# Will this change to a Trainium2 kernel pass its check?

The kernel runs 3 model parts in a row (bertb, ebf, cerebras) on the 8 cores of one Trainium2 chip. It is written with Tile and Bass and kept as a source tree under src/, which a build step joins into one file. The check builds it, runs it in the instruction-level simulator with the race detector on, and compares the outputs with a reference. The source before the change passes.

## The change

~~~diff
--- a/src/bertb/ffn.py
+++ b/src/bertb/ffn.py
@@ -15,9 +15,8 @@
     for name in ("recv", "x1T", "hidT"):
         k.nc.gpsimd.memset(k.t[name][:, :, LOC:], 0.0).then_inc(k.s.pool, 1)
     return n._replace(pool=n.pool + 4)
-def project(k, n):
+def residual(k):
     nc, s, t = k.nc, k.s, k.t
-    wo = [k.u[f"bertb_wo{h}"] for h in range(2)]
     nc.tensor.wait_ge(s.first["own"], 64)
     nc.tensor.wait_ge(s.first["rows0"], 32)
     nc.tensor.wait_ge(s.att["mx"], 2 * 16)
@@ -27,9 +26,12 @@
             part = slice(384 * b, 384 * b + 384)
             accumulate(nc, ps, [(t["ident"][0:rows, 0:m], t["own"][0:rows, i, part])], stop=False)
             accumulate(nc, ps, [(t["ones"][:, 0:m], t["rows0"][:, B_O + 384 * b : B_O + 384 * b + 384])], start=False, stop=False)
+def project(k, n):
+    nc, s, t = k.nc, k.s, k.t
+    wo = [k.u[f"bertb_wo{h}"] for h in range(2)]
     for w in wo:
         stream.arrived(nc.tensor, s, w)
-    warm(k, 1, 12)
+    warm(k, 5, 10)
     nc.tensor.wait_ge(s.rx["mix0a"], 16)
     nc.tensor.wait_ge(s.rx["mix0b"], 16)
     nc.tensor.wait_ge(s.pool, n.pool)
--- a/src/bertb/plan.py
+++ b/src/bertb/plan.py
@@ -41,7 +41,7 @@
         ("tmp1", [120, D], F32, 29952),
     ]
     return A.table(arena, A.WORK, A.END, first + over_xs + ffn)
-PE_PROJECT, PE_VEC, PE_ATTEND, PE_OUT, PE_NORM, PE_UP, PE_DOWN, PE_END = 0, 16, 19, 22, 24, 28, 52, 57
+PE_PROJECT, PE_ATTEND, PE_VEC, PE_OUT, PE_NORM, PE_UP, PE_DOWN, PE_END = 0, 16, 19, 22, 24, 28, 52, 57
 ATT = {"sc": 32, "mx": 32, "nm": 16, "rw": 16, "rc": 5, "st": 50, "ex": 50, "av": 50, "mv": 5}
 B_KQV, B_O, B_DOWN = 0, 576, 1344
 def units(ins):
--- /dev/null
+++ b/src/cerebras/fold.py
@@ -0,0 +1,47 @@
+from src.cerebras.plan import B_V
+from src.common import stream
+from src.common.mm import accumulate, cols
+from src.common.types import ALU
+from src.common.vec import column
+def bias_column(k, n):
+    b = column("cerebras_b_a")
+    k.nc.vector.tensor_copy(k.t["ba2"][:], k.t["vec"][:, b : b + 12]).then_inc(k.s.dve, 1)
+    return n._replace(dve=n.dve + 1)
+def keys_queries(k, n, bank):
+    nc, s, t = k.nc, k.s, k.t
+    nc.tensor.wait_ge(s.dve, n.dve)
+    for j, name in enumerate("qk"):
+        w = k.u[f"cerebras_{name}"]
+        stream.arrived(nc.tensor, s, w)
+        for a in range(2):
+            ps = k.arena.bank(bank, 128, 1, 2 * j + a)
+            op = accumulate(nc, ps, [(w.tensor[:, c, 128 * a : 128 * a + 128], t["ba2"][:, c : c + 1]) for c in range(12)])
+    op.then_inc(s.pe, 1)
+    nc.vector.wait_ge(s.pe, n.pe + 1)
+    bias = t["vec"][:, column("cerebras_b_q") : column("cerebras_b_k") + 2]
+    nc.vector.tensor_tensor(t["bqk2"][:], k.arena.bank(bank, 128, 4), bias, ALU.add).then_inc(s.dve, 1)
+    return n._replace(pe=n.pe + 1, dve=n.dve + 1)
+def values(k, n, bank):
+    nc, s, t = k.nc, k.s, k.t
+    w = k.u["cerebras_v"]
+    stream.arrived(nc.tensor, s, w)
+    row = k.arena.bank(bank, 1, 256)
+    accumulate(nc, row, [(t["ba2"][:, c : c + 1], w.tensor[:, c, :]) for c in range(12)]).then_inc(s.pe, 1)
+    nc.vector.wait_ge(s.first["row2"], 64)
+    nc.vector.wait_ge(s.pe, n.pe + 1)
+    b_v = t["rows2"][0:1, B_V : B_V + 256]
+    nc.vector.tensor_tensor(b_v, row, b_v, ALU.add).then_inc(s.dve, 1)
+    return n._replace(pe=n.pe + 1, dve=n.dve + 1)
+def weights(k, n, names, pe):
+    nc, s = k.nc, k.s
+    gain = cols(k.t["vec"], column("cerebras_g_a"), 12)
+    nc.vector.wait_ge(s.pe, pe)
+    for j, name in enumerate(names):
+        w, dve = k.u[f"cerebras_{name}"].tensor, n.dve + 12 * j
+        for c in range(6):
+            nc.vector.tensor_scalar(w[:, c], w[:, c], gain[c], None, ALU.mult).then_inc(s.dve, 1)
+        for c in range(6):
+            nc.vector.wait_ge(s.dve, dve + c + 1)
+            nc.vector.scalar_tensor_tensor(w[:, c], w[:, c + 6], gain[c + 6], w[:, c], ALU.mult, ALU.add).then_inc(s.dve, 1)
+    return n._replace(dve=n.dve + 12 * len(names))
+
--- a/src/cerebras/plan.py
+++ b/src/cerebras/plan.py
@@ -17,7 +17,9 @@
     return A.table(
         arena, A.WORK, A.END,
         [
-            ("hT", [128, 12, T], BF16, 0),
+            ("hx", [128, 6, T], BF16, 0),
+            ("ba2", [128, 12], BF16, 35488),
+            ("bqk2", [128, 4], F32, 35520),
             ("rows2", [128, 640], BF16, 9632),
             ("kc", [128, 2, T], BF16, 10912),
             ("qa2", [128, T], BF16, 11936),
@@ -50,7 +52,8 @@
         w = ins[f"cerebras_w_{name}"]
         a = w[:, bass.ds(pid % 2 * 256, 128)].rearrange("(k p) n -> p k n", p=128)
         b = w[:, 128:256].rearrange("(k p) n -> p k n", p=128)
-        out.append(Unit(f"cerebras_{name}", [128, 12, 256], [((heads, heads, slice(0, 128)), a), ((heads, heads, slice(128, 256)), b)], PE_PROJECT + 2 * i + 2))
+        parts = [((heads, heads, slice(0, 128)), a), ((heads, heads, slice(128, 256)), b)]
+        out.append(Unit(f"cerebras_{name}", [128, 12, 256], parts, PE_PROJECT + 2 * i + 2))
     rows = lambda name: ins[f"cerebras_w_{name}"][:, :].rearrange("(k p) n -> p k n", p=128)
     out.append(Unit("cerebras_o", [128, 12, COLS], by_chunks(rows("o"), 6), PE_NORM))
     for b in range(2):
--- a/src/cerebras/project.py
+++ b/src/cerebras/project.py
@@ -1,55 +1,42 @@
 from src.cerebras.config import SCALE, T
 from src.cerebras.plan import B_V
-from src.common import stream
 from src.common.mm import accumulate, cols, warm
 from src.common.types import ACT, ALU
-from src.common.vec import column
-def gains(k, n):
-    nc, s, t = k.nc, k.s, k.t
-    gain, bias = cols(t["vec"], column("cerebras_g_a"), 12), cols(t["vec"], column("cerebras_b_a"), 12)
-    nc.vector.wait_ge(s.rx["hand"], 16)
-    nc.scalar.wait_ge(s.rx["hand"], 16)
-    for c in range(12):
-        src = t["hand_all"][:, :, c % 6, :]
-        dst = t["hT"][:, c, :].rearrange("p (r q) -> p r q", r=8)
-        if c % 2:
-            nc.scalar.activation(out=dst, in_=src, func=ACT.Identity, bias=bias[c], scale=gain[c]).then_inc(s.act, 1)
-        else:
-            nc.vector.tensor_scalar(dst, src, gain[c], bias[c], ALU.mult, ALU.add).then_inc(s.dve, 1)
-    return n._replace(dve=n.dve + 6, act=n.act + 6)
-def transposed(k, n, name, bank):
-    nc, s, t = k.nc, k.s, k.t
-    w = k.u[f"cerebras_{name}"]
-    stream.arrived(nc.tensor, s, w)
+def transposed(k, name, bank):
+    w = k.u[f"cerebras_{name}"].tensor
     for a in range(2):
-        accumulate(nc, k.arena.bank(bank + a, 128, T), [(w.tensor[:, c, 128 * a : 128 * a + 128], t["hT"][:, c, :]) for c in range(12)]).then_inc(s.pe, 1)
+        pairs = [(w[:, c, 128 * a : 128 * a + 128], k.t["hand_all"][:, :, c, :]) for c in range(6)]
+        accumulate(k.nc, k.arena.bank(bank + a, 128, T), pairs).then_inc(k.s.pe, 1)
 def emit(k, n):
     nc, s, t = k.nc, k.s, k.t
-    warm(k, 7, 14)
+    bias = cols(t["bqk2"], 0, 4)
     nc.tensor.wait_ge(s.dve, n.dve)
     nc.tensor.wait_ge(s.act, n.act)
-    bk, bq = cols(t["vec"], column("cerebras_b_k"), 2), cols(t["vec"], column("cerebras_b_q"), 2)
-    transposed(k, n, "k", 1)
+    warm(k, 7, 10)
+    nc.tensor.wait_ge(s.rx["hand"], 16)
+    transposed(k, "k", 1)
+    nc.vector.wait_ge(s.rx["hand"], 16)
+    dst = t["hx"][:].rearrange("p c (r q) -> p c r q", r=8)
+    nc.vector.tensor_copy(dst, t["hand_all"][:].rearrange("p r c q -> p c r q")).then_inc(s.dve, 1)
     nc.vector.wait_ge(s.pe, n.pe + 1)
-    nc.vector.tensor_scalar(t["kc"][:, 0, :], k.arena.bank(1, 128, T), bk[0], None, ALU.add).then_inc(s.dve, 1)
+    nc.vector.tensor_scalar(t["kc"][:, 0, :], k.arena.bank(1, 128, T), bias[2], None, ALU.add).then_inc(s.dve, 1)
     nc.scalar.wait_ge(s.pe, n.pe + 2)
-    nc.scalar.activation(out=t["kc"][:, 1, :], in_=k.arena.bank(2, 128, T), func=ACT.Identity, bias=bk[1]).then_inc(s.act, 1)
-    transposed(k, n, "q", 3)
+    nc.scalar.activation(out=t["kc"][:, 1, :], in_=k.arena.bank(2, 128, T), func=ACT.Identity, bias=bias[3]).then_inc(s.act, 1)
+    transposed(k, "q", 3)
     nc.vector.wait_ge(s.pe, n.pe + 4)
-    nc.vector.tensor_scalar(t["qa2"][:], k.arena.bank(3, 128, T), bq[0], SCALE, ALU.add, ALU.mult).then_inc(s.dve, 1)
-    nc.vector.tensor_scalar(t["qb_raw"][:], k.arena.bank(4, 128, T), bq[1], SCALE, ALU.add, ALU.mult).then_inc(s.dve, 1)
-    nc.vector.wait_ge(s.dve, n.dve + 3)
+    nc.vector.tensor_scalar(t["qa2"][:], k.arena.bank(3, 128, T), bias[0], SCALE, ALU.add, ALU.mult).then_inc(s.dve, 1)
+    nc.vector.tensor_scalar(t["qb_raw"][:], k.arena.bank(4, 128, T), bias[1], SCALE, ALU.add, ALU.mult).then_inc(s.dve, 1)
+    nc.vector.wait_ge(s.dve, n.dve + 4)
     nc.vector.tensor_scalar(t["qb2"][:], t["qb_raw"][:, 0:128], t["par"][:, 1:2], None, ALU.mult).then_inc(s.dve, 1)
-    nc.vector.wait_ge(s.dve, n.dve + 4)
+    nc.vector.wait_ge(s.dve, n.dve + 5)
     nc.vector.scalar_tensor_tensor(t["qb2"][:], t["qb_raw"][:, 128:256], t["par"][:, 0:1], t["qb2"][:], ALU.mult, ALU.add).then_inc(s.dve, 1)
+    nc.tensor.wait_ge(s.dve, n.dve + 1)
     w = k.u["cerebras_v"]
-    stream.arrived(nc.tensor, s, w)
-    nc.tensor.wait_ge(s.first["row2"], 64)
     for i in range(2):
         ps = k.arena.bank(5 + i, 128, T)
         accumulate(nc, ps, [(t["ones"][:, 0:128], t["rows2"][:, B_V : B_V + 256])], stop=False)
-        accumulate(nc, ps, [(t["hT"][:, c, 128 * i : 128 * i + 128], w.tensor[:, c, :]) for c in range(12)], start=False).then_inc(s.pe, 1)
+        accumulate(nc, ps, [(t["hx"][:, c, 128 * i : 128 * i + 128], w.tensor[:, c, :]) for c in range(6)], start=False).then_inc(s.pe, 1)
         nc.scalar.wait_ge(s.pe, n.pe + 5 + i)
         nc.scalar.copy(t["vc"][:, i, :], ps).then_inc(s.act, 1)
-    return n._replace(pe=n.pe + 6, dve=n.dve + 5, act=n.act + 3)
+    return n._replace(pe=n.pe + 6, dve=n.dve + 6, act=n.act + 3)
 
--- a/src/ebf/hand.py
+++ b/src/ebf/hand.py
@@ -1,7 +1,7 @@
 from src.common import exchange, norm
-from src.common.mm import halves, warm
+from src.common.mm import halves
 from src.ebf.config import EPS
-def emit(k, n):
+def norm_rows(k, n):
     nc, s, t = k.nc, k.s, k.t
     m, x = 32, t["y1"][0:32, :]
     nc.gpsimd.wait_ge(s.tx, 96)
@@ -12,14 +12,18 @@
     nc.vector.wait_ge(s.act, n.act)
     norm.stats(nc, s, n.dve, n.pool, halves(x), t["stat"], m, 0, EPS, t["par"], shift=False)
     norm.apply(nc, s, n.dve + 3, n.pool + 2, t["xhat3"][:], x, t["stat"], m, 0)
-    warm(k, 1, 8)
-    nc.tensor.wait_ge(s.dve, n.dve + 4)
+    return n._replace(dve=n.dve + 4, pool=n.pool + 2)
+def send(k, n, dve):
+    nc, s, t = k.nc, k.s, k.t
+    m = 32
+    nc.tensor.wait_ge(s.dve, dve)
     for c in range(6):
         op = nc.tensor.transpose(k.arena.bank16(0, 128, m, m * c), t["xhat3"][:, 128 * c : 128 * c + 128], t["ident"][0:m, 0:m])
     op.then_inc(s.pe, 1)
     nc.vector.wait_ge(s.pe, n.pe + 1)
     nc.vector.tensor_copy(t["hand_own"][:].rearrange("p c q -> p (c q)"), k.arena.bank16(0, 128, 6 * m)).then_inc(s.dve, 1)
-    nc.gpsimd.wait_ge(s.dve, n.dve + 5)
-    exchange.gather(k, t["hand_all"][:].rearrange("p r c q -> p r (c q)"), t["hand_own"][:].rearrange("p c q -> p (c q)"), "hand", "R p f -> S p R f")
-    return n._replace(dve=n.dve + 5, pool=n.pool + 2, pe=n.pe + 1)
+    nc.gpsimd.wait_ge(s.dve, n.dve + 1)
+    to, mine = t["hand_all"][:].rearrange("p r c q -> p r (c q)"), t["hand_own"][:].rearrange("p c q -> p (c q)")
+    exchange.gather(k, to, mine, "hand", "R p f -> S p R f")
+    return n._replace(dve=n.dve + 1, pe=n.pe + 1)
 
--- a/src/ebf/mlp.py
+++ b/src/ebf/mlp.py
@@ -1,5 +1,5 @@
 from src.common import norm, stream, transpose
-from src.common.mm import accumulate, cols, halves, pair, warm
+from src.common.mm import accumulate, cols, halves, pair
 from src.common.types import ACT
 from src.common.vec import column
 from src.ebf.config import D, EPS, OWN
@@ -12,8 +12,10 @@
     norm.apply(nc, s, n.dve + 3, n.pool + 2, halves(t["xhat2"][:]), x, t["stat"], OWN, 0)
     nc.scalar.wait_ge(s.dve, n.dve + 4)
     nc.scalar.copy(halves(t["x2"][:]), x).then_inc(s.act, 1)
-    warm(k, 2, 8)
-    nc.tensor.wait_ge(s.dve, n.dve + 4)
+    return n._replace(dve=n.dve + 4, pool=n.pool + 2, act=n.act + 1)
+def turn(k, n, dve):
+    nc, s, t = k.nc, k.s, k.t
+    nc.tensor.wait_ge(s.dve, dve)
     transpose.to_psum(nc, s, k.arena, t["xhat2"], t["ident"], OWN, (0, 1))
     outs = [t["h2T"][:, c, :] for c in range(6)]
     gain, bias = cols(t["vec"], column("ebf_g_m"), 6), cols(t["vec"], column("ebf_b_m"), 6)
@@ -21,11 +23,11 @@
     transpose.out_dve(nc, s, k.arena, outs, gain, bias, OWN, 0)
     nc.scalar.wait_ge(s.pe, n.pe + 2)
     transpose.out_act(nc, s, k.arena, outs, gain, bias, OWN, 1)
-    return n._replace(dve=n.dve + 7, pool=n.pool + 2, act=n.act + 4, pe=n.pe + 2)
-def up(k, n):
+    return n._replace(dve=n.dve + 3, act=n.act + 3, pe=n.pe + 2)
+def up(k, n, dve):
     nc, s, t = k.nc, k.s, k.t
     bias = cols(t["vec"], column("ebf_b_mup"), 12)
-    nc.tensor.wait_ge(s.dve, n.dve)
+    nc.tensor.wait_ge(s.dve, dve)
     nc.tensor.wait_ge(s.act, n.act)
     for h in range(12):
         w = k.u[f"ebf_up{h // 6}"]
--- a/src/ebf/plan.py
+++ b/src/ebf/plan.py
@@ -14,10 +14,10 @@
 PE_PROJECT = PE_ATTEND + 7
 PE_MERGE = PE_PROJECT + 8
 PE_NORM_M = PE_MERGE + 4
-PE_UP = PE_NORM_M + 2
+PE_UP = PE_NORM_M + 3
 PE_DOWN = PE_UP + 12
 PE_HAND = PE_DOWN + 1
-PE_END = PE_HAND + 1
+PE_END = PE_HAND + 2
 B_V, B_MERGE, B_DOWN = 0, 768, 1536
 PB = 1552
 def tensors(arena):
--- a/src/schedule.py
+++ b/src/schedule.py
@@ -2,6 +2,7 @@
 from src.bertb import attend, ffn, load, norms, output, project
 from src.bertb import plan as bertb_plan
 from src.cerebras import attend as cer_attend
+from src.cerebras import fold
 from src.cerebras import load as cer_load
 from src.cerebras import mlp as cer_mlp
 from src.cerebras import out as cer_out
@@ -53,18 +54,19 @@
     n = project.frames(k, n)
     n = project.emit(k, n)
     n = project.half_of_b(k, n)
-    n = vec.transpose(nc, s, n, k.arena, t["vec_rows"], t["ident"], t["vec"], 0)
-    n = taps.gate(k, n)
     n = attend.emit(k, n)
     n = attend.send_a(k, n)
     attend.send_b(k)
     n = ffn.pads(k, n)
     load.late_sync(k)
     ebf_load.rows(k, n.pool)
-    n = taps.merge(k, n)
+    ffn.residual(k)
+    n = vec.transpose(nc, s, n, k.arena, t["vec_rows"], t["ident"], t["vec"], 1)
     n = ffn.project(k, n)
     stream.load(nc, s, [u for u in k.u.values() if bertb_plan.PE_OUT < u.after <= ebf_plan.PE_ATTEND])
     n = norms.norm_a(k, n)
+    n = taps.gate(k, n)
+    n = taps.merge(k, n)
     before_up = n
     ffn.up(k, n)
     n = ffn.down(k, before_up)
@@ -87,18 +89,26 @@
     stream.load(k.nc, k.s, [u for u in k.u.values() if u.after > ebf_plan.PE_ATTEND])
     n = merge.project(k, n)
     n = merge.emit(k, n)
+    n = fold.bias_column(k, n)
     n = mlp.norm_m(k, n)
+    normed = n.dve
+    n = fold.keys_queries(k, n, 3)
+    n = mlp.turn(k, n, normed)
     before_up = n
-    mlp.up(k, n)
-    n = mlp.down(k, before_up)
-    n = hand.emit(k, n)
+    mlp.up(k, n, n.dve)
+    n = fold.weights(k, n, "kq", ebf_plan.PE_NORM_M + 1)
+    n = mlp.down(k, before_up._replace(dve=n.dve))
+    n = hand.norm_rows(k, n)
+    normed = n.dve
+    n = fold.values(k, n, 1)
+    n = hand.send(k, n, normed)
+    n = fold.weights(k, n, "v", ebf_plan.PE_HAND + 1)
     ebf_output.send(k, n)
     exchange.collect(k, "out0", output.SENDS)
     return n
 def cerebras(k, n, pid):
     n = cer_load.masks(k, n)
     cer_load.residual(k, pid)
-    n = cer_project.gains(k, n)
     n = cer_project.emit(k, n)
     n = cer_attend.emit(k, n)
     n = cer_out.emit(k, n)
~~~

## Review

The change folds the Cerebras gain into the weights and its bias into the q, k and v biases, reorders the vector transpose and adds tiles. Which calls stand in which order in src/schedule.py before the change, and what sits between the moved calls?

~~~text
$ cat -n src/schedule.py | sed -n '1,80p'
1	from contextlib import ExitStack
2	from src.bertb import attend, ffn, load, norms, output, project
3	from src.bertb import plan as bertb_plan
4	from src.cerebras import attend as cer_attend
5	from src.cerebras import load as cer_load
6	from src.cerebras import mlp as cer_mlp
7	from src.cerebras import out as cer_out
8	from src.cerebras import output as cer_output
9	from src.cerebras import plan as cer_plan
10	from src.cerebras import project as cer_project
11	from src.common import arena as A
12	from src.common import consts, exchange, sems, stream, vec
13	from src.common.kernel import Kernel
14	from src.common.types import BF16, Counts
15	from src.ebf import attend as ebf_attend
16	from src.ebf import gate, hand, merge, mlp, norm_in, taps
17	from src.ebf import load as ebf_load
18	from src.ebf import output as ebf_output
19	from src.ebf import plan as ebf_plan
20	from src.ebf import project as ebf_project
21	def run(tc, ins, outs):
22	    nc = tc.nc
23	    with ExitStack() as stack:
24	        arena = A.Arena(nc, stack)
25	        t = consts.tensors(arena) | bertb_plan.tensors(arena) | ebf_plan.tensors(arena) | cer_plan.tensors(arena)
26	        shapes = {"y0": [1280, 768], "y1": [768, 768], "y1_all": [256, 768], "xpad": [264, 768], "pbpad": [12, ebf_plan.PB]}
27	        dram = {name: nc.dram_tensor(f"{name}_rows", shape, BF16) for name, shape in shapes.items()}
28	        pid = nc.sync.partition_id()
29	        units = stream.place(arena, bertb_plan.units(ins) + ebf_plan.units(ins, dram["pbpad"], pid) + cer_plan.units(ins, pid))
30	        k = Kernel(nc, sems.alloc(tc), t, units, arena, ins, dram)
31	        done = {(k.s.done, 1): [dram["y0"][:]], (k.s.done, 2): [dram["y1"][:]], (k.s.done, 3): [t["y2_all0"][:]]}
32	        rest = [x[:] for name, x in t.items() if name != "y2_all0"] + [u.tensor[:] for u in units.values()]
33	        done[k.s.done, 4] = rest + [arena.psum[:]] + [dram[x][:] for x in ("y1_all", "xpad", "pbpad")]
34	        with tc.tile_critical(name="stack", done=done):
35	            n = bertb(k, pid)
36	            n = ebf(k, n, pid)
37	            cerebras(k, n, pid)
38	        store(tc, outs, dram, t)
39	def bertb(k, pid):
40	    nc, s, t = k.nc, k.s, k.t
41	    n = Counts()
42	    consts.load_id(nc, s, t)
43	    load.first_act(k)
44	    load.first_sync(k)
45	    n = consts.emit(nc, s, n, t)
46	    load.first_pool(k)
47	    load.rows_sync(k)
48	    load.own_sync(k, pid)
49	    vec.load(nc, s, k.ins, t["vec_rows"])
50	    cer_load.columns(k, pid)
51	    ebf_load.position_bias(k)
52	    stream.load(nc, s, [u for u in k.u.values() if u.after <= bertb_plan.PE_OUT])
53	    n = project.frames(k, n)
54	    n = project.emit(k, n)
55	    n = project.half_of_b(k, n)
56	    n = vec.transpose(nc, s, n, k.arena, t["vec_rows"], t["ident"], t["vec"], 0)
57	    n = taps.gate(k, n)
58	    n = attend.emit(k, n)
59	    n = attend.send_a(k, n)
60	    attend.send_b(k)
61	    n = ffn.pads(k, n)
62	    load.late_sync(k)
63	    ebf_load.rows(k, n.pool)
64	    n = taps.merge(k, n)
65	    n = ffn.project(k, n)
66	    stream.load(nc, s, [u for u in k.u.values() if bertb_plan.PE_OUT < u.after <= ebf_plan.PE_ATTEND])
67	    n = norms.norm_a(k, n)
68	    before_up = n
69	    ffn.up(k, n)
70	    n = ffn.down(k, before_up)
71	    n = norms.norm_m1(k, n, bertb_plan.PE_END - 1)
72	    return taps.select(k, n)
73	def ebf(k, n, pid):
74	    n = norm_in.emit(k, n)
75	    n = ebf_project.keys(k, n)
76	    n = ebf_project.values(k, n)
77	    ebf_project.send(k, n)
78	    n = norms.norm_m0(k, n, bertb_plan.PE_END)
79	    output.send(k, n)
80	    n = gate.up(k, n)
~~~

The lines gave the order of bertb and the start of ebf: vec.transpose at 56, taps.gate at 57, taps.merge at 64, ffn.project at 65. What does ffn.py do in full: which banks, and which counts, do project, up and down use?

~~~text
$ cat -n src/bertb/ffn.py | sed -n '1,80p'
1	from src.bertb.config import LOC, WIDE
2	from src.bertb.plan import B_DOWN, B_O
3	from src.common import stream
4	from src.common.mm import accumulate, pair, warm
5	from src.common.types import ACT
6	from src.common.vec import column
7	COLS = (slice(0, 64), slice(64, WIDE))
8	ORDER = (1, 0)
9	def halves(k, i, bank):
10	    if i:
11	        return [pair(k.arena, bank, 128)[:, b] for b in range(2)]
12	    return [k.arena.bank(bank, 64, 384, row0=64 * b) for b in range(2)]
13	def pads(k, n):
14	    k.nc.gpsimd.memset(k.t["rows1"][:], 0.0).then_inc(k.s.pool, 1)
15	    for name in ("recv", "x1T", "hidT"):
16	        k.nc.gpsimd.memset(k.t[name][:, :, LOC:], 0.0).then_inc(k.s.pool, 1)
17	    return n._replace(pool=n.pool + 4)
18	def project(k, n):
19	    nc, s, t = k.nc, k.s, k.t
20	    wo = [k.u[f"bertb_wo{h}"] for h in range(2)]
21	    nc.tensor.wait_ge(s.first["own"], 64)
22	    nc.tensor.wait_ge(s.first["rows0"], 32)
23	    nc.tensor.wait_ge(s.att["mx"], 2 * 16)
24	    for i in ORDER:
25	        rows, m = ((64, 64), (120, 128))[i]
26	        for b, ps in enumerate(halves(k, i, 2 * i)):
27	            part = slice(384 * b, 384 * b + 384)
28	            accumulate(nc, ps, [(t["ident"][0:rows, 0:m], t["own"][0:rows, i, part])], stop=False)
29	            accumulate(nc, ps, [(t["ones"][:, 0:m], t["rows0"][:, B_O + 384 * b : B_O + 384 * b + 384])], start=False, stop=False)
30	    for w in wo:
31	        stream.arrived(nc.tensor, s, w)
32	    warm(k, 1, 12)
33	    nc.tensor.wait_ge(s.rx["mix0a"], 16)
34	    nc.tensor.wait_ge(s.rx["mix0b"], 16)
35	    nc.tensor.wait_ge(s.pool, n.pool)
36	    for i in ORDER:
37	        for r in range(8):
38	            for b, ps in enumerate(halves(k, i, 2 * i)):
39	                w = wo[r % 2].tensor[:, r // 2, 384 * b : 384 * b + 384]
40	                op = accumulate(nc, ps, [(t["recv"][:, r, COLS[i]], w)], start=False, stop=r == 7)
41	        op.then_inc(s.pe, 1)
42	    return n._replace(pe=n.pe + 2)
43	def up(k, n):
44	    nc, s, t = k.nc, k.s, k.t
45	    nc.tensor.wait_ge(s.dve, n.dve)
46	    nc.tensor.wait_ge(s.act, n.act)
47	    for h in range(24):
48	        w = k.u[f"bertb_up{h // 6}"]
49	        if h % 6 == 0:
50	            stream.arrived(nc.tensor, s, w)
51	        ps, free = k.arena.bank(h % 4, 128, LOC), (s.act, n.act + h - 3) if h >= 4 else None
52	        weights = lambda c: w.tensor[:, c, 128 * (h % 6) : 128 * (h % 6) + 128]
53	        accumulate(nc, ps, [(weights(c), t["x1T"][:, c, 0:LOC]) for c in range(6)], after=free).then_inc(s.pe, 1)
54	        nc.scalar.wait_ge(s.pe, n.pe + h + 1)
55	        bias = t["vec"][:, column("bertb_b_up") + h : column("bertb_b_up") + h + 1]
56	        nc.scalar.activation(out=t["hidT"][:, h, 0:LOC], in_=ps, func=ACT.Gelu_apprx_tanh, bias=bias).then_inc(s.act, 1)
57	    return n._replace(pe=n.pe + 24, act=n.act + 24)
58	def down(k, n):
59	    nc, s, t = k.nc, k.s, k.t
60	    for i in ORDER:
61	        m = (64, 128)[i]
62	        for b, ps in enumerate(halves(k, i, 4 + 2 * i)):
63	            bias = t["rows0"][:, B_DOWN + 384 * b : B_DOWN + 384 * b + 384]
64	            accumulate(nc, ps, [(t["ones"][:, 0:m], bias)], stop=False)
65	            for c in range(3):
66	                accumulate(nc, ps[:, 128 * c : 128 * c + 128], [(t["x1T"][:, 3 * b + c, COLS[i]], t["ident"][:])], start=False, stop=False)
67	    for h in range(24):
68	        w = k.u[f"bertb_down{h // 6}"]
69	        if h % 6 == 0:
70	            stream.arrived(nc.tensor, s, w)
71	        nc.tensor.wait_ge(s.act, n.act + h + 1)
72	        for i in ORDER:
73	            for b, ps in enumerate(halves(k, i, 4 + 2 * i)):
74	                op = accumulate(nc, ps, [(t["hidT"][:, h, COLS[i]], w.tensor[:, h % 6, 384 * b : 384 * b + 384])], start=False, stop=h == 23)
75	            if h == 23 or (h % 6 == 5 and i == ORDER[1]):
76	                op.then_inc(s.pe, 1)
77	    return n._replace(pe=n.pe + 29, act=n.act + 24)
~~~

After the change, ffn.project accumulates into banks 0, 2 and 3 while bank 1 is free of its groups (lines 9 to 12 and 26). What does attend.emit in src/bertb/attend.py wait on?

~~~text
$ cat -n src/bertb/attend.py | sed -n '68,147p'
68	    values, exps = k.t["vab"][:, i, "ab".index(head), :], k.t["pt"][:, e % RING, 0:nq]
69	    accumulate(
70	        nc, k.arena.bank(mix_bank(c), 128, nq), [(values, exps)], start=i == 0, stop=i == N_KEY - 1, after=(att["ex"], e + 1)
71	    ).then_inc(att["av"], 1)
72	def inverse(k, n, c):
73	    nc, s, att, t = k.nc, k.s, k.s.att, k.t
74	    nq = CHUNKS[c][2]
75	    nc.scalar.wait_ge(att["av"], N_KEY * (c + 1))
76	    if c:
77	        nc.scalar.wait_ge(att["mv"], c)
78	    nc.scalar.activation(out=t["rinv"][:, 0:nq], in_=k.arena.bank(mix_bank(c), 64, nq, row0=64), func=ACT.Ln).then_inc(s.act, 1)
79	    nc.scalar.wait_ge(s.act, n.act + 2 * c + 1)
80	    nc.scalar.activation(out=t["rinv"][:, 0:nq], in_=t["rinv"][:, 0:nq], func=ACT.Exp, scale=-1.0).then_inc(s.act, 1)
81	def mix(k, n, c):
82	    nc, s, att, t = k.nc, k.s, k.s.att, k.t
83	    head, q0, nq = CHUNKS[c]
84	    num, rinv = k.arena.bank(mix_bank(c), 64, nq), t["rinv"][:, 0:nq]
85	    nc.vector.wait_ge(s.act, n.act + 2 * c + 2)
86	    if head == "a":
87	        nc.vector.tensor_tensor(t["mixa"][:, q0 : q0 + nq], num, rinv, ALU.mult).then_inc(att["mv"], 1)
88	        return
89	    dve = n.dve + 2 * (c - 3)
90	    for half in range(2):
91	        nc.vector.tensor_scalar(t["kept"][:, half, 0:nq], rinv, t["par"][0:64, 1 - half : 2 - half], None, ALU.mult).then_inc(s.dve, 1)
92	    for half in range(2):
93	        nc.vector.wait_ge(s.dve, dve + 1 + half)
94	        out = t["send"][64:128]
95	        if q0 == 0:
96	            out, by = out[:, :, 32 * half : 32 * half + 32], lambda ap: ap.rearrange("p (r q) -> p r q", r=8)
97	        else:
98	            out = out[:, :, 64:].rearrange("p r (g q) -> p g r q", g=3)[:, :, :, 20 * half : 20 * half + 20]
99	            by = lambda ap: ap.rearrange("p (g r q) -> p g r q", g=3, r=8)
100	        op = nc.vector.tensor_tensor(out, by(num), by(t["kept"][:, half, 0:nq]), ALU.mult)
101	    op.then_inc(att["mv"], 1)
102	HALVES = [(c, u, half) for c in range(len(CHUNKS)) for u in range(len(units(c))) for half in range(2)]
103	EARLY = 8
104	def step(j):
105	    return (j - EARLY) * 27 // 20 if j < 28 else 2 * j - 28
106	def ahead(c, i):
107	    out = [(score, *HALVES[j]) for j in range(EARLY, len(HALVES)) if step(j) == N_KEY * c + i]
108	    if i >= 8 and c + 1 < len(CHUNKS):
109	        u = len(units(c + 1))
110	        out += [(turn, c + 1, j) for j in range(u) if (j == u - 1) == (i == 9)]
111	    return out
112	def run(k, item):
113	    item[0](k, *item[1:])
114	    if item[0] is score and item[3] == 1:
115	        negate(k, *item[1:3])
116	def emit(k, n):
117	    nc, s = k.nc, k.s
118	    nc.tensor.wait_ge(s.act, n.act)
119	    nc.tensor.wait_ge(s.dve, n.dve)
120	    nc.tensor.wait_ge(s.pool, 12)
121	    nc.scalar.preload_act_table_set("natural_log_exp_and_others")
122	    nc.scalar.wait_ge(s.pe, n.pe)
123	    nc.vector.wait_ge(s.pe, n.pe)
124	    nc.vector.memset(k.t["mixa"][:, T:], 0.0)
125	    for c in range(3):
126	        for half in HALVES[2 * c : 2 * c + 2]:
127	            run(k, (score, *half))
128	        project.values(k, n, c)
129	    turn(k, 0, 0)
130	    turn(k, 0, 1)
131	    row_copy(k, 0)
132	    for half in HALVES[6:EARLY]:
133	        run(k, (score, *half))
134	    nc.tensor.wait_ge(s.act, n.act + 3)
135	    n = n._replace(pe=n.pe + 3, act=n.act + 3)
136	    for c in range(len(CHUNKS)):
137	        turned(k, c, 0)
138	        turned(k, c, 1)
139	        for i in range(N_KEY):
140	            exponential(k, c, i)
141	            if i == 1 and c:
142	                inverse(k, n, c - 1)
143	                mix(k, n, c - 1)
144	            for item in ahead(c, i):
145	                run(k, item)
146	            product(k, c, i)
147	            if i + 2 < N_KEY:
~~~

attend.emit makes the tensor engine wait for s.dve at line 119 and for s.pool of 12 at line 120. What follows line 147 in src/bertb/attend.py: which last waits and counts do emit, send_a and send_b leave?

~~~text
$ cat -n src/bertb/attend.py | sed -n '146,185p'
146	            product(k, c, i)
147	            if i + 2 < N_KEY:
148	                turned(k, c, i + 2)
149	        if c + 1 < len(CHUNKS):
150	            row_copy(k, c + 1)
151	    inverse(k, n, c)
152	    mix(k, n, c)
153	    return n._replace(act=n.act + 2 * len(CHUNKS), dve=n.dve + 4)
154	def send_a(k, n):
155	    nc, s, t = k.nc, k.s, k.t
156	    nc.gpsimd.wait_ge(s.att["mv"], 3)
157	    nc.gpsimd.wait_ge(s.pool, n.pool)
158	    send = t["send"][0:64]
159	    nc.gpsimd.tensor_copy(send[:, :, 0:64], t["mixa"][:, 0:SEG0].rearrange("p (r q) -> p r q", r=8)).then_inc(s.pool, 1)
160	    segs = windows(t["mixa"], SEG0 - 4, 40).rearrange("p (g r) q -> p g r q", g=3)
161	    nc.gpsimd.tensor_copy(send[:, :, 64:].rearrange("p r (g q) -> p g r q", g=3), segs).then_inc(s.pool, 1)
162	    nc.gpsimd.wait_ge(s.pool, n.pool + 2)
163	    scatter(k, slice(0, 64), "mix0a")
164	    return n._replace(pool=n.pool + 2)
165	def send_b(k):
166	    k.nc.gpsimd.wait_ge(k.s.att["mv"], len(CHUNKS))
167	    scatter(k, slice(64, 128), "mix0b")
168	def scatter(k, rows, sem):
169	    t = k.t
170	    exchange.scatter(k, t["recv"][rows, :, 0:LOC], t["send"][rows].rearrange("p r q -> p (r q)"), sem, "R p (S f) -> S p R f")
~~~

The change puts vec.transpose behind ffn.residual, which waits for first own and rows0. What does vec.transpose in src/common/vec.py wait on, write and increment, and at what width of bank?

~~~text
$ cat -n src/common/vec.py | sed -n '1,70p'
1	from concourse import bass
2	COLUMNS = [
3	    ("bertb_b_up", 24), ("ebf_g_a", 6), ("ebf_b_a", 6), ("ebf_g_g", 6), ("ebf_b_g", 6), ("ebf_b_q", 6), ("ebf_b_k", 6),
4	    ("ebf_b_in", 24), ("ebf_b_o", 6), ("ebf_b_out", 6), ("bertb_g_a", 6), ("bertb_b_a", 6), ("ebf_g_m", 6), ("ebf_b_m", 6), (None, 8),
5	    ("ebf_g_s", 12), ("ebf_b_s", 12), ("ebf_taps", 84), ("ebf_b_mup", 12), (None, 8),
6	    ("ebf_merge_taps", 36), ("cerebras_g_a", 12), ("cerebras_b_a", 12), ("cerebras_g_m", 12), ("cerebras_b_m", 12),
7	    ("cerebras_b_q", 2), ("cerebras_b_k", 2), ("cerebras_b_up", 6), (None, 34),
8	]
9	BY_CORE = ("cerebras_b_q", "cerebras_b_k")
10	N_DMA = sum(name is not None for name, _ in COLUMNS) - len(BY_CORE)
11	def column(name):
12	    c = 0
13	    for other, n in COLUMNS:
14	        if other == name:
15	            return c
16	        c += n
17	    raise KeyError(name)
18	def load(nc, s, ins, rows):
19	    nc.sync.wait_ge(s.dve, 2)
20	    for name, n in COLUMNS:
21	        if name and name not in BY_CORE:
22	            c = column(name)
23	            nc.sync.dma_start(out=rows[c % 128 : c % 128 + n, c // 128, :], in_=bass.AP(ins[name], 0, [[128, n], [1, 128]])).then_inc(
24	                s.first["vec"], 16
25	            )
26	def transpose(nc, s, n, arena, rows, ident, vec, bank):
27	    nc.tensor.wait_ge(s.first["vec"], 16 * N_DMA)
28	    nc.tensor.wait_ge(s.first["vec2"], 64)
29	    for i in range(3):
30	        nc.tensor.transpose(arena.bank16(bank, 128, 128, 128 * i), rows[:, i, :], ident[:]).then_inc(s.pe, 1)
31	    nc.vector.wait_ge(s.pe, n.pe + 3)
32	    nc.vector.tensor_copy(vec[:], arena.bank16(bank, 128, 384)).then_inc(s.dve, 1)
33	    return n._replace(pe=n.pe + 3, dve=n.dve + 1)
~~~

src/common/vec.py line 30 raises s.pe by 3, and the vector engine now copies bank 1 to vec (line 32). In src/ebf/mlp.py, which banks do up and down take, and which waits cover bank 1 for fold.values and bank 3 for fold.keys_queries?

~~~text
$ cat -n src/ebf/mlp.py | sed -n '1,70p'
1	from src.common import norm, stream, transpose
2	from src.common.mm import accumulate, cols, halves, pair, warm
3	from src.common.types import ACT
4	from src.common.vec import column
5	from src.ebf.config import D, EPS, OWN
6	from src.ebf.plan import B_DOWN
7	def norm_m(k, n):
8	    nc, s, t = k.nc, k.s, k.t
9	    x = pair(k.arena, 4, OWN)
10	    nc.vector.wait_ge(s.pe, n.pe)
11	    norm.stats(nc, s, n.dve, n.pool, x, t["stat"], OWN, 0, EPS, t["par"], shift=False)
12	    norm.apply(nc, s, n.dve + 3, n.pool + 2, halves(t["xhat2"][:]), x, t["stat"], OWN, 0)
13	    nc.scalar.wait_ge(s.dve, n.dve + 4)
14	    nc.scalar.copy(halves(t["x2"][:]), x).then_inc(s.act, 1)
15	    warm(k, 2, 8)
16	    nc.tensor.wait_ge(s.dve, n.dve + 4)
17	    transpose.to_psum(nc, s, k.arena, t["xhat2"], t["ident"], OWN, (0, 1))
18	    outs = [t["h2T"][:, c, :] for c in range(6)]
19	    gain, bias = cols(t["vec"], column("ebf_g_m"), 6), cols(t["vec"], column("ebf_b_m"), 6)
20	    nc.vector.wait_ge(s.pe, n.pe + 1)
21	    transpose.out_dve(nc, s, k.arena, outs, gain, bias, OWN, 0)
22	    nc.scalar.wait_ge(s.pe, n.pe + 2)
23	    transpose.out_act(nc, s, k.arena, outs, gain, bias, OWN, 1)
24	    return n._replace(dve=n.dve + 7, pool=n.pool + 2, act=n.act + 4, pe=n.pe + 2)
25	def up(k, n):
26	    nc, s, t = k.nc, k.s, k.t
27	    bias = cols(t["vec"], column("ebf_b_mup"), 12)
28	    nc.tensor.wait_ge(s.dve, n.dve)
29	    nc.tensor.wait_ge(s.act, n.act)
30	    for h in range(12):
31	        w = k.u[f"ebf_up{h // 6}"]
32	        if h % 6 == 0:
33	            stream.arrived(nc.tensor, s, w)
34	        ps, free = k.arena.bank(h % 4, 128, OWN), (s.act, n.act + h - 3) if h >= 4 else None
35	        weights = lambda c: w.tensor[:, c, 128 * (h % 6) : 128 * (h % 6) + 128]
36	        accumulate(nc, ps, [(weights(c), t["h2T"][:, c, :]) for c in range(6)], after=free).then_inc(s.pe, 1)
37	        nc.scalar.wait_ge(s.pe, n.pe + h + 1)
38	        nc.scalar.activation(out=t["hid1T"][:, h, 0:OWN], in_=ps, func=ACT.Silu, bias=bias[h]).then_inc(s.act, 1)
39	    return n._replace(pe=n.pe + 12, act=n.act + 12)
40	def down(k, n):
41	    nc, s, t = k.nc, k.s, k.t
42	    for b in range(2):
43	        ps = pair(k.arena, 6, 128)[:, b]
44	        part = slice(384 * b, 384 * b + 384)
45	        accumulate(nc, ps, [(t["ident"][0:OWN, :], t["x2"][:, part])], stop=False)
46	        accumulate(nc, ps, [(t["ones"][:, 0:128], t["rows1"][:, B_DOWN + 384 * b : B_DOWN + 384 * b + 384])], start=False, stop=False)
47	    for h in range(12):
48	        w = k.u[f"ebf_down{h // 6}"]
49	        if h % 6 == 0:
50	            stream.arrived(nc.tensor, s, w)
51	        nc.tensor.wait_ge(s.act, n.act + h + 1)
52	        for b in range(2):
53	            op = accumulate(nc, pair(k.arena, 6, 128)[:, b], [(t["hid1T"][:, h, :], w.tensor[:, h % 6, 384 * b : 384 * b + 384])], start=False, stop=h == 11)
54	    op.then_inc(s.pe, 1)
55	    n = n._replace(pe=n.pe + 12, act=n.act + 12)
56	    nc.vector.wait_ge(s.pe, n.pe + 1)
57	    nc.vector.tensor_copy(t["y1"][:, 0:384], pair(k.arena, 6, OWN)[:, 0]).then_inc(s.dve, 1)
58	    nc.scalar.wait_ge(s.pe, n.pe + 1)
59	    nc.scalar.copy(t["y1"][:, 384:], pair(k.arena, 6, OWN)[:, 1]).then_inc(s.act, 1)
60	    return n._replace(pe=n.pe + 1, dve=n.dve + 1, act=n.act + 1)
~~~

In src/ebf/mlp.py up uses banks 0 to 3 and down waits s.act for all twelve reads (line 51) before fold.values takes bank 1; up waits n.dve, which includes the bqk2 read of bank 3. In src/bertb/norms.py, does norm_a write bank 1 only after the vec copy?

~~~text
$ cat -n src/bertb/norms.py | sed -n '1,75p'
1	from src.bertb.config import EPS
2	from src.common import norm, transpose
3	from src.common.mm import cols, halves, pair, warm
4	from src.common.types import ALU
5	from src.common.vec import column
6	def stats0(k, n, ps, shift):
7	    nc, s, stat = k.nc, k.s, k.t["stat"]
8	    nc.vector.bn_stats(out=stat[:, 0:6], in_=ps).then_inc(s.dve, 1)
9	    nc.vector.wait_ge(s.dve, n.dve + 1)
10	    nc.vector.tensor_copy(stat[0:64, 6:12], stat[64:128, 0:6]).then_inc(s.dve, 1)
11	    nc.vector.wait_ge(s.dve, n.dve + 2)
12	    two = stat[0:64, 0:12].rearrange("p (a b) -> p a b", a=2)
13	    nc.vector.bn_aggr(out=stat[0:64, norm.MEAN : norm.VAR + 1], in_=two).then_inc(s.dve, 1)
14	    norm.rstd(nc, s, n.dve + 3, n.pool, stat, 64, 0, EPS, k.t["par"])
15	    if shift:
16	        norm.shift_op(nc, s, n.pool + 2, stat, 64, 0)
17	    nc.vector.wait_ge(s.pool, n.pool + 2 + shift)
18	    last = norm.SHIFT if shift else norm.RSTD
19	    nc.vector.tensor_copy(stat[64:128, norm.MEAN : last + 1], stat[0:64, norm.MEAN : last + 1]).then_inc(s.dve, 1)
20	def norm_a(k, n):
21	    nc, s, t = k.nc, k.s, k.t
22	    gain, bias = cols(t["vec"], column("bertb_g_a"), 6), cols(t["vec"], column("bertb_b_a"), 6)
23	    x1, x0 = pair(k.arena, 2, 120), k.arena.bank(0, 128, 384)
24	    nc.vector.wait_ge(s.pe, n.pe - 1)
25	    norm.stats(nc, s, n.dve, n.pool, x1, t["stat"], 120, 16, EPS, t["par"], shift=False)
26	    norm.apply(nc, s, n.dve + 3, n.pool + 2, halves(t["zhat1"][:]), x1, t["stat"], 120, 16)
27	    nc.vector.wait_ge(s.pe, n.pe)
28	    stats0(k, n._replace(dve=n.dve + 4, pool=n.pool + 2), x0, True)
29	    nc.scalar.wait_ge(s.dve, n.dve + 8)
30	    norm.normalize(nc, s, t["zhat0"][:], x0, t["stat"], 128, 0)
31	    warm(k, 1, 5)
32	    nc.tensor.wait_ge(s.dve, n.dve + 4)
33	    transpose.to_psum(nc, s, k.arena, t["zhat1"], t["ident"], 120, (4, 5))
34	    outs = [t["x1T"][:, c, 64:184] for c in range(6)]
35	    nc.vector.wait_ge(s.pe, n.pe + 1)
36	    transpose.out_dve(nc, s, k.arena, outs, gain, bias, 120, 4)
37	    nc.scalar.wait_ge(s.pe, n.pe + 2)
38	    transpose.out_act(nc, s, k.arena, outs, gain, bias, 120, 5)
39	    warm(k, 1, 7)
40	    nc.tensor.wait_ge(s.act, n.act + 1)
41	    for c in range(3):
42	        op = nc.tensor.transpose(k.arena.bank16(6 + c // 2, 128, 128, 128 * (c % 2)), t["zhat0"][:, 128 * c : 128 * c + 128], t["ident"][:])
43	        if c:
44	            op.then_inc(s.pe, 1)
45	    for b in range(2):
46	        nc.vector.wait_ge(s.pe, n.pe + 3 + b)
47	        for c in ((0, 1), (2,))[b]:
48	            for half in range(2):
49	                src = k.arena.bank16(6 + b, 128, 64, 128 * (c % 2) + 64 * half)
50	                chunk = c + 3 * half
51	                nc.vector.tensor_scalar(t["x1T"][:, chunk, 0:64], src, gain[chunk], bias[chunk], ALU.mult, ALU.add).then_inc(s.dve, 1)
52	    return n._replace(dve=n.dve + 17, pool=n.pool + 5, act=n.act + 4, pe=n.pe + 4)
53	def norm_m1(k, n, pe):
54	    nc, s, t = k.nc, k.s, k.t
55	    ps = pair(k.arena, 6, 120)
56	    nc.vector.wait_ge(s.first["bcast"], 32)
57	    nc.vector.wait_ge(s.pe, pe)
58	    norm.stats(nc, s, n.dve, n.pool, ps, t["stat"], 120, 16, EPS, t["par"], shift=False)
59	    nc.vector.wait_ge(s.dve, n.dve + 3)
60	    scale(k, n._replace(dve=n.dve + 3, pool=n.pool + 2), halves(t["tmp1"][:]), ps, halves(t["gm_bm"][:, 0, :]), t["stat"][0:120, 16:32])
61	    nc.vector.scalar_tensor_tensor(
62	        t["y0b"][:], t["tmp1"][:], t["stat"][0:120, 16 + norm.RSTD : 17 + norm.RSTD], t["gm_bm"][:, 1, :], ALU.mult, ALU.add
63	    ).then_inc(s.dve, 1)
64	    return n._replace(dve=n.dve + 5, pool=n.pool + 2)
65	def norm_m0(k, n, pe):
66	    nc, s, t = k.nc, k.s, k.t
67	    ps = k.arena.bank(4, 128, 384)
68	    nc.vector.wait_ge(s.first["bcast0"], 64)
69	    nc.vector.wait_ge(s.pe, pe)
70	    stats0(k, n, ps, False)
71	    nc.vector.wait_ge(s.dve, n.dve + 4)
72	    scale(k, n._replace(dve=n.dve + 4, pool=n.pool + 2), t["tmp0"][:], ps, t["gm_bm0"][:, 0, :], t["stat"][:, 0:16])
73	    rstd = t["stat"][:, norm.RSTD : norm.RSTD + 1]
74	    nc.vector.scalar_tensor_tensor(t["y0a"][:], t["tmp0"][:], rstd, t["gm_bm0"][:, 1, :], ALU.mult, ALU.add).then_inc(s.dve, 1)
75	    return n._replace(dve=n.dve + 6, pool=n.pool + 2)
~~~

In norm_a, warm(k, 1, 5) at line 31 stands on the tensor engine before the s.dve wait of line 32, and the vec copy now reads bank 1. Does warm in src/common/mm.py write the bytes of that bank, and does it wait on anything first?

~~~text
$ cat -n src/common/mm.py | sed -n '1,20p'
1	def accumulate(nc, out, pairs, start=True, stop=True, after=None):
2	    for i, (lhsT, rhs) in enumerate(pairs):
3	        op = nc.tensor.matmul(out, lhsT, rhs, start=start and i == 0, stop=stop and i == len(pairs) - 1)
4	        if after and i == 0:
5	            op.wait_op(after[0], after[1], "sem-ge")
6	    return op
7	def warm(k, bank, n):
8	    for _ in range(n):
9	        k.nc.tensor.matmul(k.arena.bank(bank, 128, 512), k.t["ident"][:], k.t["ones"][:], start=True, stop=True)
10	def pair(arena, bank, m):
11	    return arena.bank(bank, m, 1024).rearrange("p (b x) -> p b x", b=2)[:, :, 0:384]
12	def halves(ap):
13	    return ap.rearrange("p (b x) -> p b x", b=2)
14	def cols(vec, first, n):
15	    return [vec[:, first + i : first + i + 1] for i in range(n)]
~~~

How does src/common/arena.py turn bank and bank16 into PSUM bytes, so that the overlap of warm and the transpose in bank 1 can be worked out?

~~~text
$ cat -n src/common/arena.py | sed -n '1,35p'
1	from src.common.types import BF16, F32, U8
2	BASE = 16512
3	SLOT = 9216
4	N_SLOT = 11
5	CONST = BASE + N_SLOT * SLOT
6	CONST_BYTES = 4096
7	DIAG = CONST + CONST_BYTES
8	DIAG_BYTES = 30720
9	WORK = DIAG + DIAG_BYTES
10	END = 229344
11	BANK = 512
12	class Arena:
13	    def __init__(self, nc, stack):
14	        self.nc = nc
15	        stack.enter_context(nc.sbuf_tensor("slab", [128, END - BASE], U8))
16	        self.psum = nc.alloc_psum_tensor("psum", [128, 8 * BANK], F32)
17	        self.psum16 = self.psum[:].bitcast(BF16)
18	    def place(self, name, shape, dtype, offset):
19	        assert BASE <= offset and offset % 32 == 0, (name, offset)
20	        return self.nc.alloc_sbuf_tensor_at(name, shape, dtype, offset=offset)
21	    def bank(self, b, rows, cols, lo=0, row0=0):
22	        return self.psum[row0 : row0 + rows, b * BANK + lo : b * BANK + lo + cols]
23	    def bank16(self, b, rows, cols, lo=0):
24	        return self.psum16[0:rows, 2 * b * BANK + lo : 2 * b * BANK + lo + cols]
25	def table(arena, base, limit, rows):
26	    out = {}
27	    for name, shape, dtype, offset in rows:
28	        size = 4 if dtype == F32 else 2
29	        for n in shape[1:]:
30	            size *= n
31	        assert base + offset + size <= limit, (name, base + offset + size, limit)
32	        out[name] = arena.place(name, shape, dtype, base + offset)
33	    return out
~~~

bank 1 is PSUM columns 512 to 1023 and warm writes all 512 of them without waiting, while the transposes fill its first 384 BF16 columns and no tensor wait from ffn.py line 33 to norms.py line 31 covers the vector copy. How do the docs define what the race detector reports?

~~~text
$ grep -rnE '[Rr]ace.?[Dd]etect|data race|happens.before|vector clock' docs
(library or docs, not printed)
~~~

The PSUM page, line 206, says the detector judges unordered accesses of two engines by bank and quadrant, whatever the bytes. Which lines of src/common/exchange.py raise rx, and can they come after the vec copy of the vector engine?

~~~text
$ grep -rnE 'def |rx|wait_ge|then_inc|sem' src/common/exchange.py
4:def scatter(k, out, in_, sem, pattern):
5:    k.nc.gpsimd.remote_dma_broadcast_einops(out, in_, remote_sem=k.s.rx[sem], local_sem=k.s.tx, rearrange=pattern)
6:def gather(k, out, in_, sem, pattern, **sizes):
7:    k.nc.gpsimd.remote_dma_broadcast_einops(out, in_, remote_sem=k.s.rx[sem], local_sem=k.s.tx, repeat=pattern, sizes=sizes or None)
8:def arms(k):
14:        def send(out, in_, sem):
16:                out_ap=out, in_ap=in_, remote_sem=k.s.rx[sem], local_sem=k.s.sent, pid=to.pnc, routing_id=to.rid, dma_engine_mask=mask
19:def collect(k, sem, count):
22:            k.nc.gpsimd.wait_ge(k.s.rx[sem], count * sum(engines(r) for r in range(N_CORE)))
23:    k.nc.gpsimd.nop().then_inc(k.s.done, 1)
24:def leave(k, broadcasts, sends):
26:        k.nc.gpsimd.wait_ge(k.s.sent, engines(arm.logical % N_CORE) * sends)
27:    k.nc.gpsimd.wait_ge(k.s.tx, ARRIVED * broadcasts)
28:def engines(rank):
~~~

src/common/exchange.py lines 4 to 5 tie rx to a scatter by gpsimd, which no line places after the vec copy. In src/ebf/merge.py, who reads bank 3 last, and does the tensor engine wait for that reader before fold.keys_queries would write it?

~~~text
$ cat -n src/ebf/merge.py | sed -n '1,60p'
1	from src.common import stream
2	from src.common.mm import accumulate, cols, pair
3	from src.common.types import ACT, ALU
4	from src.common.vec import column
5	from src.ebf.config import LOC, MID, OWN, near
6	from src.ebf.plan import B_MERGE
7	def project(k, n):
8	    nc, s, t = k.nc, k.s, k.t
9	    w = k.u["ebf_o"]
10	    bias = cols(t["vec"], column("ebf_b_o"), 6)
11	    nc.tensor.wait_ge(s.dve, n.dve - 3)
12	    for c in range(6):
13	        op = nc.tensor.transpose(k.arena.bank16(c // 3, 128, LOC, LOC * (c % 3)), t["mixn"][0:LOC, 128 * c : 128 * c + 128], t["ident"][0:LOC, 0:LOC])
14	        if c % 3 == 2:
15	            op.then_inc(s.pe, 1)
16	    flat = lambda b: t["mixT1"][:, 3 * b : 3 * b + 3, :].rearrange("p c q -> p (c q)")
17	    nc.vector.wait_ge(s.pe, n.pe + 1)
18	    nc.vector.tensor_copy(flat(0), k.arena.bank16(0, 128, 3 * LOC)).then_inc(s.dve, 1)
19	    nc.scalar.wait_ge(s.pe, n.pe + 2)
20	    nc.scalar.copy(flat(1), k.arena.bank16(1, 128, 3 * LOC)).then_inc(s.act, 1)
21	    stream.arrived(nc.tensor, s, w)
22	    nc.tensor.wait_ge(s.dve, n.dve + 1)
23	    nc.tensor.wait_ge(s.act, n.act + 1)
24	    for m in range(6):
25	        free = (s.act if m % 2 else s.dve, (n.act if m % 2 else n.dve) + m // 2) if m >= 4 else None
26	        ps = k.arena.bank(2 + m % 4, 128, MID)
27	        weights = lambda c: w.tensor[:, c, 128 * m : 128 * m + 128]
28	        accumulate(nc, ps, [(weights(c), near(t["mixT1"][:, c, :])) for c in range(6)], after=free).then_inc(s.pe, 1)
29	        dst = t["pairT"][:, m, :]
30	        if m % 2:
31	            nc.scalar.wait_ge(s.pe, n.pe + 2 + m + 1)
32	            nc.scalar.activation(out=dst, in_=ps, func=ACT.Identity, bias=bias[m]).then_inc(s.act, 1)
33	        else:
34	            nc.vector.wait_ge(s.pe, n.pe + 2 + m + 1)
35	            nc.vector.tensor_scalar(dst, ps, bias[m], None, ALU.add).then_inc(s.dve, 1)
36	    nc.vector.wait_ge(s.dve, n.dve + 4)
37	    nc.vector.wait_ge(s.act, n.act + 4)
38	    for side, edge in ((2, slice(0, 1)), (3, slice(MID - 1, MID))):
39	        nc.vector.tensor_scalar(t["pairT"][:, :, edge], t["pairT"][:, :, edge], t["par"][:, side : side + 1], None, ALU.mult).then_inc(s.dve, 1)
40	    return n._replace(pe=n.pe + 8, dve=n.dve + 6, act=n.act + 4)
41	def emit(k, n):
42	    nc, s, t = k.nc, k.s, k.t
43	    nc.tensor.wait_ge(s.dve, n.dve)
44	    nc.tensor.wait_ge(s.act, n.act)
45	    for b in range(2):
46	        ps = pair(k.arena, 4, 128)[:, b]
47	        part = slice(384 * b, 384 * b + 384)
48	        accumulate(nc, ps, [(t["sel"][:], t["y0b"][:, part])], stop=False)
49	        accumulate(nc, ps, [(t["ones"][:, 0:128], t["rows1"][:, B_MERGE + 384 * b : B_MERGE + 384 * b + 384])], start=False, stop=False)
50	    for g in range(3):
51	        for c in range(4 * g, 4 * g + 4):
52	            x = t["pairT"][:, c, :].rearrange("p (g q) -> p g q", g=3)
53	            op = accumulate(nc, k.arena.bank(g, 128, OWN, OWN * (c % 4)), [(t["dg3"][:, c, j, :], x[:, :, j : j + 32]) for j in range(3)])
54	        op.then_inc(s.pe, 1)
55	        out = t["mT"][:, 4 * g : 4 * g + 4, 0:OWN]
56	        if g % 2:
57	            nc.scalar.wait_ge(s.pe, n.pe + g + 1)
58	            nc.scalar.copy(out, k.arena.bank(g, 128, 4 * OWN).rearrange("p (c q) -> p c q", c=4)).then_inc(s.act, 1)
59	        else:
60	            nc.vector.wait_ge(s.pe, n.pe + g + 1)
~~~

src/ebf/merge.py line 44 covers bank 3. What does the check report for the unguarded bank 1 between the vec copy and the warm of norm_a?

## Verdict

1. The change moves vec.transpose from before attend to between ffn.residual and ffn.project, from bank 0 to bank 1, and moves the warm of ffn.project to bank 5.
2. Before: attend.emit (attend.py 119) made the tensor engine wait for s.dve including the vec copy, and bank 1 had no reader at norms.py 31.
3. Now: the vector engine copies bank 1 to vec (vec.py 32). The tensor engine goes on through arrived, rx mix0a, rx mix0b and s.pool (ffn.py 30 to 35), none of which follows the copy. Then norms.py 31, warm(k, 1, 5), writes all 512 columns of bank 1 (mm.py 9); the s.dve wait stands at line 32, one line late.
4. The PSUM page says that unordered accesses of two engines to one bank and quadrant are reported. This risk weighs most and should fire, even if the copy likely ends earlier in time.
5. Closed: bank 3 is covered by merge.py 44, bank 1 in fold.values by mlp.py 51.
6. Open, weighed lower: the rounding of folded weights, the row2 loads and readers of hand_all after the projection were not opened.

Forecast: data race.

## The check

~~~text
tile_stack_bertb_ebf_cerebras.py: 43 modules, 2032 lines
E   concourse.bass_interp.WorkerRaceCondition: Worker process crashed during simulation: 1 (exit code 1), 2 (exit code 1), 3 (exit code 1), 4 (exit code 1), 5 (exit code 1), 6 (exit code 1), 7 (exit code 1), 8 (exit code 1)
E   Worker 1 raised bass_rust.PsumBankConflict: PSUM bank conflict (core 0): PE WRITE(psum) and the earlier DVE READ(psum) both use PSUM bank 1, partitions 0-31, and nothing orders them: the earlier instruction is DVE instruction #95 and engine PE is only synchronized with DVE instructions through #94. Two engines may not access one 2048-byte PSUM bank within the same 32-partition quadrant at the same time, reads included and whether or not their bytes overlap (here partitions 0-127 on DVE and 0-127 on PE): the bank is one single-ported RAM per partition and the hardware does not arbitrate. On trn2 the NEFF runs to completion and NRT reports TRAINIUM_NC_ERROR_TYPE_PSUM_COLLISION (NRT_EXEC_COMPLETED_WITH_ERR, code 1004), a colliding read can return corrupted data and a colliding Activation or DVE write is mostly dropped; measured for every pairing of a PE write, an Activation read or write and a DVE read or write in one block, clean across quadrants and across banks. Order the two with a semaphore wait, or put them on different banks. (neuron-cc's scheduler fences such pairs, in a pas
E   Prior Instruction I-1180 : DVE TensorCopy wait:S[pe]>=22 out=[dt.float32@timed_kernel/vec_97_set:[[384, 128], [1, 384]]] in=[dt.bfloat16@psum_set+1024:[[8192, 128], [1, 384]]]  update:S[dve]++1 layer=timed_kernel
E   Current Instruction I-1326 :  PE Matmult out=[dt.float32@psum_set+512:[[4096, 128], [1, 512]]] in=[dt.bfloat16@timed_kernel/ones_96_set:[[512, 128], [1, 512]], dt.bfloat16@timed_kernel/ident_94_set:[[128, 128], [1, 128]]] start_tensor_calc=True stop_tensor_calc=True tile_size=(128, 128) tile_position=(0, 0)  layer=timed_kernel
E   Prior READ AP: PhysicalAccessPattern(ap=[[8192, 128], [1, 384]], offset=1024, dtype=dt.bfloat16, dynamic_ap_info=None, memref='psum', memsetref='psum_set', shape_register=None, bass_ap=None)
E   Current WRITE AP: PhysicalAccessPattern(ap=[[4096, 128], [1, 512]], offset=512, dtype=dt.float32, dynamic_ap_info=None, memref='psum', memsetref='psum_set', shape_register=None, bass_ap=None)
E   Prior Instruction Traceback:
E     File "test_sim_stack_bertb_ebf_cerebras.py", line 1161, in test_tile_stack_bertb_ebf_cerebras
E       _rtest()
E     File "test_sim_stack_bertb_ebf_cerebras.py", line 867, in test_tile_stack_bertb_ebf_cerebras
E       _ret = tile_stack_bertb_ebf_cerebras_kernel(tc, ins, outs)
E     File "src/main.py:15, in tile_stack_bertb_ebf_cerebras_kernel
E       schedule__run(tc, ins, outs)
E     File "src/schedule.py:36, in schedule__run
E       n = schedule__bertb(k, pid)
E     File "src/schedule.py:64, in schedule__bertb
E       n = common_vec__transpose(nc, s, n, k.arena, t["vec_rows"], t["ident"], t["vec"], 1)
E     File "src/common/vec.py:32, in common_vec__transpose
E       nc.vector.tensor_copy(vec[:], arena.bank16(bank, 128, 384)).then_inc(s.dve, 1)
E   Current Instruction Traceback:
E     File "test_sim_stack_bertb_ebf_cerebras.py", line 1161, in test_tile_stack_bertb_ebf_cerebras
E       _rtest()
E     File "test_sim_stack_bertb_ebf_cerebras.py", line 867, in test_tile_stack_bertb_ebf_cerebras
E       _ret = tile_stack_bertb_ebf_cerebras_kernel(tc, ins, outs)
E     File "src/main.py:15, in tile_stack_bertb_ebf_cerebras_kernel
E       schedule__run(tc, ins, outs)
E     File "src/schedule.py:36, in schedule__run
E       n = schedule__bertb(k, pid)
E     File "src/schedule.py:67, in schedule__bertb
E       n = bertb_norms__norm_a(k, n)
E     File "src/bertb/norms.py:31, in bertb_norms__norm_a
E       common_mm__warm(k, 1, 5)
E     File "src/common/mm.py:9, in common_mm__warm
E       k.nc.tensor.matmul(k.arena.bank(bank, 128, 512), k.t["ident"][:], k.t["ones"][:], start=True, stop=True)
E   (The other workers' errors are in this exception's `raised`, and on stderr.)
1 failed
~~~

## Finding the cause

The check reported the predicted conflict: the vec copy of vec.py line 32 against warm at norms.py line 31, both in bank 1. Bank 5 was last read by the attention exponentials, for which the last product waits on ex (attend.py lines 68 to 71), and norm_a transposes into it only afterwards. Does the warm pass in bank 5?

The message names a DVE TensorCopy (src/common/vec.py line 32, s.pe of 22) that reads PSUM bank 1 and an unordered PE Matmult of warm(k, 1, 5) at src/bertb/norms.py line 31. The change calls vec.transpose with bank 1 after ffn.residual; this copy is DVE instruction 95, while PE is synchronized with DVE only through 94. Between the transposes and that warm, ffn.project waits for arrivals, rx mix0a, rx mix0b and s.pool, none of which follows the copy; the wait on s.dve stands one line after the warm. The change moved the warm of ffn.project to bank 5 but left the one of norm_a in bank 1.

~~~diff
--- a/src/bertb/norms.py
+++ b/src/bertb/norms.py
@@ -28,7 +28,7 @@
     stats0(k, n._replace(dve=n.dve + 4, pool=n.pool + 2), x0, True)
     nc.scalar.wait_ge(s.dve, n.dve + 8)
     norm.normalize(nc, s, t["zhat0"][:], x0, t["stat"], 128, 0)
-    warm(k, 1, 5)
+    warm(k, 5, 5)
     nc.tensor.wait_ge(s.dve, n.dve + 4)
     transpose.to_psum(nc, s, k.arena, t["zhat1"], t["ident"], 120, (4, 5))
     outs = [t["x1T"][:, c, 64:184] for c in range(6)]
~~~

The conflict in bank 1 should go away: the warm writes bank 5, whose readers in attend are done, and the warm at line 39 follows the s.dve wait of line 32. The kernel likely passes, with the rounding of the folded weights and the lines not yet opened as the remaining risk.

~~~text
tile_stack_bertb_ebf_cerebras.py: 43 modules, 2032 lines
Relative error of output 0 in the simulator: 3.541e-03
Relative error of output 1 in the simulator: 5.658e-03
Relative error of output 2 in the simulator: 6.468e-03
1 passed
~~~

## Why

The change calls vec.transpose with PSUM bank 1 after ffn.residual, so the vector engine's copy into vec (src/common/vec.py line 32) reads bank 1. On the tensor engine, ffn.project then waits on arrivals, rx mix0a, rx mix0b and s.pool, none of which follows that copy, and norm_a issued warm(k, 1, 5) into bank 1 one line before its s.dve wait (src/bertb/norms.py lines 31 and 32). Worker 1 raised PsumBankConflict: PE was synchronized with DVE only through instruction 94, and the copy was 95. Moving only that warm to bank 5 made the check pass, which isolates the cause.

Here the bank read by the vec copy held where the tensor engine's next write to it came after an s.dve wait counting the copy, and failed where a warm came before that wait.

Read before the verdict: src/schedule.py:1-80, src/bertb/ffn.py:1-80, src/bertb/attend.py:68-147, src/bertb/attend.py:146-185, src/common/vec.py:1-70, src/ebf/mlp.py:1-70, src/bertb/norms.py:1-75, src/common/mm.py:1-20, src/common/arena.py:1-35, src/ebf/merge.py:1-60.
